# Will this change to a Trainium2 kernel pass its check?

The kernel runs 3 model parts in a row (loftr, wavlm, wan) on the 8 cores of one Trainium2 chip. It is written with Tile and Bass and kept as a source tree under src/, which a build step joins into one file. The check builds it, runs it in the instruction-level simulator with the race detector on, and compares the outputs with a reference. The source before the change passes.

## The change

~~~diff
--- a/src/common/fmnorm.py
+++ b/src/common/fmnorm.py
@@ -5,7 +5,7 @@
         Buf(f"{name}_xb", (P, kt, t), BF16, stage, stage),
         Buf(f"{name}_c", (P, kt, t), F32, stage, stage),
         Buf(f"{name}_sq", (P, kt, t), BF16, stage, stage),
-        Buf(f"{name}_r", (P, 2, t), F32, stage, stage),
+        Buf(f"{name}_r", (P, t), F32, stage, stage),
     ]
 def feature_sum(k, src, what):
     kt, t = src.shape[1], src.shape[2]
@@ -20,29 +20,33 @@
 def inv_root(k, out, total, n, eps):
     k.nc.scalar.activation(out=out, in_=total, func=ACT.Ln, scale=1.0 / n, bias=k.consts.scalar[eps])
     k.nc.scalar.activation(out=out, in_=out, func=ACT.Exp, scale=-0.5)
+def halves(kt):
+    return slice(0, kt // 2), slice(kt // 2, kt)
 def layernorm(k, name, x, out, eps, gain=None, bias=None, xb=None, wide=None, fill=()):
     nc, (kt, t) = k.nc, x.shape[1:]
     n = kt * P
     c, sq, r = (k.tile(f"{name}_{s}") for s in ("c", "sq", "r"))
     if xb is None:
         xb = k.tile(f"{name}_xb")[:]
-        nc.scalar.copy(out=xb, in_=x)
+        for s in halves(kt):
+            nc.scalar.copy(out=xb[:, s, :], in_=x[:, s, :])
     total = feature_sum(k, xb, "sum")
     for work in fill[:1]:
         work()
-    nc.vector.scalar_tensor_tensor(out=c[:], in0=across(total[:], kt), scalar=-1.0 / n, in1=x, op0=ALU.mult, op1=ALU.add)
-    nc.scalar.activation(out=sq[:], in_=c[:], func=ACT.Square)
+    for s in halves(kt):
+        nc.vector.scalar_tensor_tensor(out=c[:, s, :], in0=across(total[:], kt // 2), scalar=-1.0 / n, in1=x[:, s, :], op0=ALU.mult, op1=ALU.add)
+        nc.scalar.activation(out=sq[:, s, :], in_=c[:, s, :], func=ACT.Square)
     total = feature_sum(k, sq[:], "sqs")
     for work in fill[1:]:
         work()
-    inv_root(k, r[:, 0, :], total[:], n, eps)
+    inv_root(k, r[:], total[:], n, eps)
     if gain is None:
-        nc.vector.tensor_tensor(out=out, in0=c[:], in1=across(r[:, 0, :], kt), op=ALU.mult)
+        for s in halves(kt):
+            nc.vector.tensor_tensor(out=out[:, s, :], in0=c[:, s, :], in1=across(r[:], kt // 2), op=ALU.mult)
         return
-    nc.vector.tensor_tensor(out=c[:], in0=c[:], in1=across(r[:, 0, :], kt), op=ALU.mult)
-    first = out if wide is None else wide
     for i in range(kt):
-        nc.vector.tensor_scalar(out=first[:, i, :], in0=c[:, i, :], scalar1=gain[:, i : i + 1], scalar2=bias[:, i : i + 1], op0=ALU.mult, op1=ALU.add)
+        nc.vector.scalar_tensor_tensor(out=c[:, i, :], in0=c[:, i, :], scalar=gain[:, i : i + 1], in1=r[:], op0=ALU.mult, op1=ALU.mult)
+        nc.scalar.activation(out=out[:, i, :], in_=c[:, i, :], func=ACT.Identity, bias=bias[:, i : i + 1])
     if wide is not None:
-        nc.scalar.copy(out=out, in_=wide)
+        nc.gpsimd.tensor_tensor(out=wide, in0=c[:], in1=down(bias, t), op=ALU.add)
 
--- a/src/common/order.py
+++ b/src/common/order.py
@@ -1,8 +1,14 @@
 from src.common.kernel import F32, P
 def stage(k):
     k.tc.no_sync_barrier()
-def warm(k, n):
-    ps = k.spare.tile([P, 512], F32, "warm")
+def warm(k, n, behind=None):
+    rhs = k.consts.table if behind is None else behind
+    ps = k.spare.tile([P, rhs.shape[1]], F32, "warm")
     for _ in range(n):
-        k.nc.tensor.matmul(ps[:], k.consts.ones, k.consts.table, start=True, stop=True)
+        k.nc.tensor.matmul(ps[:], k.consts.ones[0 : rhs.shape[0], :], rhs, start=True, stop=True)
+def flat(tile, n=512):
+    view = tile[:]
+    if len(view.shape) == 3:
+        view = view.rearrange("p a b -> p (a b)")
+    return view[:, 0:n]
 
--- a/src/common/stream.py
+++ b/src/common/stream.py
@@ -9,7 +9,7 @@
     queue: str = "sync"
 def short(dst, src):
     n = src.shape[-1]
-    if len(src.shape) == 1 or n <= RUN:
+    if len(src.shape) < 3 or n <= RUN:
         return [(dst, src)]
     lead = (slice(None),) * (len(src.shape) - 1)
     return [(dst[(*lead, slice(a, min(a + RUN, n)))], src[(*lead, slice(a, min(a + RUN, n)))]) for a in range(0, n, RUN)]
--- a/src/common/tokenmlp.py
+++ b/src/common/tokenmlp.py
@@ -10,6 +10,13 @@
             for j, (lhsT, rhs) in enumerate(pairs):
                 k.mark = k.nc.tensor.matmul(ps[:, i, :], lhsT, rhs, start=j == 0, stop=j == len(pairs) - 1)
         done(a, ps)
+def adding(k, out, res):
+    def done(a, ps):
+        m = ps.shape[1]
+        for s in (slice(0, m // 2), slice(m // 2, m)):
+            to = slice(a + s.start, a + s.stop)
+            k.nc.vector.tensor_tensor(out=out[:, to, :], in0=ps[:, s, :], in1=res[:, to, :], op=ALU.add)
+    return done
 def cols(w, kt, n):
     return w[:, kt, n * P : (n + 1) * P]
 def gelu_into(k, pre, hid, bias):
--- a/src/loftr/plan.py
+++ b/src/loftr/plan.py
@@ -24,11 +24,11 @@
         Buf("l_p1", (P, TILES, T), BF16, "l.attn", "l.attn"),
         Buf("l_send", (WIDE, 8, OWN), BF16, "l.attn", "l.attn"),
         Buf("l_got", (WIDE, 8, OWN), BF16, "l.attn", "l.proj"),
-        Buf("l_wo", (WIDE, 8, KT * P), BF16, "l.attn", "l.proj"),
+        Buf("l_wo", (WIDE, 8, KT * P), BF16, "start", "l.proj"),
         Buf("l_x1", (P, KT, OWN), F32, "l.proj", "l.mlp"),
         Buf("l_h2", (P, KT, OWN), BF16, "l.proj", "l.mlp"),
         Buf("l_wup", (P, KT, HIDDEN), BF16, "start", "l.mlp"),
-        Buf("l_wdn", (P, HIDDEN // P, KT * P), BF16, "l.proj", "l.mlp"),
+        Buf("l_wdn", (P, HIDDEN // P, KT * P), BF16, "start", "l.mlp"),
         Buf("l_pre", (P, HIDDEN // P, OWN), F32, "l.mlp", "l.mlp"),
         Buf("l_hid", (P, HIDDEN // P, OWN), BF16, "l.mlp", "l.mlp"),
         Buf("l_y", (P, KT, HEAD), BF16, "l.mlp", "w.proj"),
@@ -43,10 +43,10 @@
     def rows(name):
         return lambda k, t: [(t[:], k.ins[name].rearrange("(kt p) c -> p kt c", p=P))]
     return [
-        *(Load(f"l_in{i}", x_rows(i), "scalar") for i in range(TILES)),
+        *(Load(f"l_in{i}", x_rows(i)) for i in range(TILES)),
         Load("l_wqkv", lambda k, t: headsplit.weight_pieces(k, t, D, *(k.ins[f"loftr_w_{c}"] for c in "qkv"))),
         Load("l_own", own_rows),
-        Load("l_wo", lambda k, t: headsplit.head_rows(t[0:D], k.ins["loftr_w_o"], D) + headsplit.half_rows(t[D:WIDE], k.ins["loftr_w_o"], D), "scalar"),
+        Load("l_wo", lambda k, t: headsplit.head_rows(t[0:D], k.ins["loftr_w_o"], D) + headsplit.half_rows(t[D:WIDE], k.ins["loftr_w_o"], D)),
         Load("l_wup", rows("loftr_w_mup")),
         Load("l_wdn", rows("loftr_w_mdown")),
     ]
--- a/src/loftr/tail.py
+++ b/src/loftr/tail.py
@@ -7,10 +7,7 @@
     got, wo, x1 = k.tile("l_got"), k.tile("l_wo"), k.tile("l_x1")
     def pairs(n):
         return ((wo[:, r, n * P : (n + 1) * P], got[:, r, :]) for r in range(8))
-    def done(a, ps):
-        span = slice(a, a + ps.shape[1])
-        k.nc.vector.tensor_tensor(out=x1[:, span, :], in0=ps[:], in1=k.tile("l_res")[:, span, :], op=ALU.add)
-    tokenmlp.project(k, pairs, KT, OWN, done)
+    tokenmlp.project(k, pairs, KT, OWN, tokenmlp.adding(k, x1, k.tile("l_res")))
     fmnorm.layernorm(k, "l_ln2", x1[:], k.tile("l_h2")[:], EPS, cols["g_m"], cols["b_m"], fill=fill)
 def mlp(k, cols):
     h, wup, wdn, hid = k.tile("l_h2"), k.tile("l_wup"), k.tile("l_wdn"), k.tile("l_hid")
--- a/src/schedule.py
+++ b/src/schedule.py
@@ -3,7 +3,7 @@
 from src.common.arena import Arena, Banks
 from src.common.exchange import Exchange
 from src.common.kernel import Kernel
-from src.common.order import stage, warm
+from src.common.order import flat, stage, warm
 from src.common.stream import Stream
 from src.loftr import attention as l_attention
 from src.loftr import norm as l_norm
@@ -49,14 +49,12 @@
     stage(k)
     l_attention.project(k, cols)
     stage(k)
-    k.stream.at("l.attn", k.mark)
     gate = l_attention.run(k)
     stage(k)
     k.stream.at("l.proj", gate)
-    warm(k, 14)
-    l_tail.project(k, cols, fill=[lambda: warm(k, 3), lambda: warm(k, 3)])
+    warm(k, 16, flat(k.tile("l_send")))
+    l_tail.project(k, cols, fill=[lambda: warm(k, 5), lambda: warm(k, 6)])
     stage(k)
-    k.stream.at("l.mlp", k.mark)
     l_tail.mlp(k, cols)
     k.gate = l_tail.hand_over(k)
 def wavlm(k):
@@ -68,27 +66,26 @@
     n_modulation.silu(k, k.n_cols)
     w_attention.bias_tiles(k)
     stage(k)
-    warm(k, 16)
+    warm(k, 20, flat(k.tile("l_y"), 384))
     w_attention.project(k, cols)
     stage(k)
-    k.stream.at("w.attn", k.mark)
     gate = w_attention.run(k)
     stage(k)
     k.stream.at("w.proj", gate)
     l_tail.output(k)
-    warm(k, 12)
-    w_tail.project(k, cols, fill=[lambda: warm(k, 3), lambda: n_modulation.make(k, k.n_cols, 0)])
+    n_modulation.make(k, k.n_cols, 0)
+    warm(k, 12, flat(k.tile("w_send")))
+    w_tail.project(k, cols, fill=[lambda: warm(k, 5), lambda: warm(k, 6)])
     stage(k)
-    k.stream.at("w.mlp", k.mark)
     w_tail.up(k, cols)
     stage(k)
     n_modulation.derive_first(k)
     n_weights.effective(k)
     w_tail.down_and_add(k)
     stage(k)
-    w_tail.norm(k, cols, fill=[lambda: warm(k, 3), lambda: n_weights.biases(k, k.n_cols)])
+    w_tail.norm(k, cols, fill=[lambda: warm(k, 5), lambda: n_weights.biases(k, k.n_cols)])
     stage(k)
-    k.gate = n_tail.first_norm(k, fill=[lambda: warm(k, 3), lambda: n_memory.turn(k)])
+    k.gate = n_tail.first_norm(k, fill=[lambda: warm(k, 5), lambda: n_memory.turn(k)])
 def wan(k):
     cols = k.n_cols
     stage(k)
@@ -112,19 +109,18 @@
     n_modulation.derive_others(k, cols)
     n_tail.residual(k)
     n_memory.scale(k)
-    warm(k, 12)
+    warm(k, 12, flat(k.tile("n_sendB")))
     stage(k)
     n_tail.project(k)
     stage(k)
-    k.stream.at("n.query", k.mark)
-    n_tail.queries(k, cols)
+    n_tail.queries(k, cols, fill=lambda: warm(k, 6))
     stage(k)
     n_cross.run(k)
     stage(k)
-    n_tail.output(k, cols, fill=[lambda: warm(k, 3), lambda: warm(k, 6)])
+    n_tail.output(k, cols, fill=[lambda: warm(k, 5), lambda: warm(k, 8)])
     stage(k)
     w_tail.store_output(k)
-    warm(k, 12)
+    warm(k, 16, flat(k.tile("n_h")))
     n_mlp.up(k, cols)
     stage(k)
     n_mlp.down_parts(k)
--- a/src/wan/mlp.py
+++ b/src/wan/mlp.py
@@ -36,6 +36,6 @@
             k.nc.tensor.matmul(ps[:], k.consts.eye, got[:, j, r], start=r == 0, stop=r == 7)
         k.nc.vector.tensor_tensor(out=t[:, span, :], in0=ps[:], in1=down(gate[:, span], OWN), op=ALU.mult)
         k.nc.vector.tensor_tensor(out=y[:, span, :], in0=t[:, span, :], in1=x2[:, span, :], op=ALU.add)
-    collect(k, "n", y[:])
-    store(k, "n", k.outs[2])
+        collect(k, f"n{j}", y[:, span, :])
+        store(k, f"n{j}", k.outs[2][:, j * PER * P : (j + 1) * PER * P])
 
--- a/src/wan/plan.py
+++ b/src/wan/plan.py
@@ -8,8 +8,8 @@
 QKV = 4 * D + WIDE
 def early():
     return [
-        Buf("n_wmod0", (P, KT, MODS[0] * P), BF16, "w.proj", "w.mlp"),
-        Buf("n_wmod1", (P, KT, MODS[1] * P), BF16, "n.qkv", "n.rope"),
+        Buf("n_wmod0", (P, KT, MODS[0] * P), BF16, "w.qkv", "w.mlp"),
+        Buf("n_wmod1", (P, KT, MODS[1] * P), BF16, "w.proj", "n.rope"),
         Buf("n_silu", (P, KT), BF16, "w.qkv", "n.rope"),
         Buf("n_modown0", (P, MODS[0]), F32, "w.proj", "w.mlp"),
         Buf("n_modown1", (P, MODS[1]), F32, "n.rope", "n.attn"),
@@ -17,10 +17,10 @@
         Buf("n_mod1", (P, 8, MODS[1]), F32, "n.rope", "n.out"),
         *(Buf(f"n_modx{i}", (P, KT), F32, "n.attn" if i else "w.proj", "n.out") for i in range(4)),
         Buf("n_shift", (P, KT), BF16, "w.proj", "n.qkv"),
-        Buf("n_mem", (P, KT * P), BF16, "w.mlp", "n.qkv"),
+        Buf("n_mem", (P, KT * P), BF16, "w.proj", "n.qkv"),
         Buf("n_memT", (P, KT, P), BF16, "w.norm", "n.qkv"),
-        Buf("n_wck", (P, KT, GROUP * D), BF16, "w.mlp", "n.qkv"),
-        Buf("n_wcv", (P, KT, GROUP * D), BF16, "w.mlp", "n.qkv"),
+        Buf("n_wck", (P, KT, GROUP * D), BF16, "w.proj", "n.qkv"),
+        Buf("n_wcv", (P, KT, GROUP * D), BF16, "w.proj", "n.qkv"),
         Buf("n_bcv", (1, GROUP * D), BF16, "start", "n.qkv"),
         Buf("n_bv", (1, WIDE), BF16, "start", "n.qkv"),
         Buf("n_bveff", (1, WIDE), BF16, "w.norm", "n.qkv"),
@@ -33,7 +33,7 @@
         Buf("n_ckr", (P, 2, P), F32, "n.proj", "n.proj"),
         Buf("n_ck", (P, 8, GROUP, P), BF16, "n.rope", "n.cross"),
         Buf("n_cv", (P, 8, GROUP * D), BF16, "n.rope", "n.cross"),
-        Buf("n_trig", (P, 2, TILES, D // 2), BF16, "w.mlp", "n.qkv"),
+        Buf("n_trig", (P, 2, TILES, D // 2), BF16, "w.proj", "n.qkv"),
         Buf("n_trig2", (P, 2, TILES, D // 2, 2), BF16, "n.qkv", "n.qkv"),
         Buf("n_cos", (P, T), BF16, "n.qkv", "n.rope"),
         Buf("n_sin", (P, T), BF16, "n.qkv", "n.rope"),
@@ -68,7 +68,7 @@
     pairs = HEADS // 2
     return [
         Buf("n_woA", (D, 8, F), BF16, "n.qkv", "n.proj"),
-        Buf("n_woB", (D // 2, 8, F), BF16, "n.rope", "n.proj"),
+        Buf("n_woB", (D // 2, 8, F), BF16, "n.qkv", "n.proj"),
         Buf("n_wcq", (P, KT, F), BF16, "n.rope", "n.proj"),
         Buf("n_wco", (P, KT, F), BF16, "n.proj", "n.co"),
         Buf("n_res", (P, KT, OWN), F32, "n.proj", "n.proj"),
@@ -86,14 +86,14 @@
         Buf("n_x2", (P, KT, OWN), F32, "n.co", "n.out"),
         Buf("n_h", (P, KT, OWN), BF16, "n.co", "n.up"),
         Buf("n_hT", (P, SENDS, 8, KT // SENDS, OWN), BF16, "n.co", "n.up"),
-        Buf("n_wup", (P, KT, UP), BF16, "n.query", "n.up"),
-        Buf("n_wdn", (P, len(UP_TILES), F), BF16, "n.query", "n.down"),
+        Buf("n_wup", (P, KT, UP), BF16, "n.proj", "n.up"),
+        Buf("n_wdn", (P, len(UP_TILES), F), BF16, "n.proj", "n.down"),
         Buf("n_hid", (P, len(UP_TILES), T), BF16, "n.up", "n.down"),
         Buf("n_part", (P, SENDS, 8, KT // SENDS, OWN), BF16, "n.down", "n.out"),
         Buf("n_parts", (P, SENDS, 8, KT // SENDS, OWN), BF16, "n.down", "n.out"),
         Buf("n_y", (P, KT, OWN), BF16, "n.out", "n.out"),
         Buf("n_ysum", (P, KT, OWN), F32, "n.out", "n.out"),
-    ] + fmnorm.plan("n_ln1", HALF, OWN, "w.norm") + fmnorm.plan("n_ln2", KT, OWN, "n.co") + collect.plan("n", OWN, KT, "n.out", "n.out")
+    ] + fmnorm.plan("n_ln1", HALF, OWN, "w.norm") + fmnorm.plan("n_ln2", KT, OWN, "n.co") + [b for i in range(SENDS) for b in collect.plan(f"n{i}", OWN, KT // SENDS, "n.out", "n.out")]
 def buffers():
     return early() + attention() + tail() + vectors.plan("n", 104, "start", "w.qkv", "n.out")
 def mod_slice(k, group):
@@ -102,7 +102,10 @@
 def mod_columns(k, tile, group):
     return [(tile[:], k.ins["wan_w_mod"][:, mod_slice(k, group)].rearrange("(kt p) c -> p kt c", p=P))]
 def first_loads():
-    return [Load("n_wmod0", lambda k, t: mod_columns(k, t, 0))]
+    return [
+        Load("n_wmod0", lambda k, t: mod_columns(k, t, 0)),
+        Load("n_wraw", lambda k, t: headsplit.weight_pieces(k, t, D, *(k.ins[f"wan_w_{c}"] for c in "qkv"))),
+    ]
 def loads():
     def rows(name):
         return lambda k, t: [(t[:], k.ins[name].rearrange("(kt p) c -> p kt c", p=P))]
@@ -111,14 +114,13 @@
     def down_rows(k, t):
         return [(t[0:n, i, :], k.ins["wan_w_down"][a : a + n, :]) for i, (a, n) in enumerate(UP_TILES)]
     return [
-        Load("n_wraw", lambda k, t: headsplit.weight_pieces(k, t, D, *(k.ins[f"wan_w_{c}"] for c in "qkv"))),
         Load("n_trig", trig),
         Load("n_mem", lambda k, t: [(t[:], k.ins["wan_mem"][:, :])]),
         Load("n_wck", rows("wan_w_ck")),
         Load("n_wcv", rows("wan_w_cv")),
         Load("n_wmod1", lambda k, t: mod_columns(k, t, 1)),
         Load("n_woA", lambda k, t: headsplit.head_rows(t[:], k.ins["wan_w_o"], D)),
-        Load("n_woB", lambda k, t: headsplit.half_rows(t[:], k.ins["wan_w_o"], D), "scalar"),
+        Load("n_woB", lambda k, t: headsplit.half_rows(t[:], k.ins["wan_w_o"], D)),
         Load("n_wcq", rows("wan_w_cq")),
         Load("n_wco", rows("wan_w_co")),
         Load("n_wup", rows("wan_w_up")),
--- a/src/wan/tail.py
+++ b/src/wan/tail.py
@@ -25,23 +25,22 @@
         k.nc.vector.tensor_tensor(out=x1[:, span, :], in0=x1[:, span, :], in1=res[:, span, :], op=ALU.add)
         k.nc.scalar.copy(out=k.tile("n_x1b")[:, span, :], in_=x1[:, span, :])
     tokenmlp.project(k, pairs, KT, OWN, done)
-def queries(k, cols):
+def queries(k, cols, fill):
     x, w, raw, sq, r, q = (k.tile(n) for n in ("n_x1b", "n_wcq", "n_cqraw", "n_cqsq", "n_cqr", "n_cq"))
     def done(a, ps):
         span = slice(a, a + ps.shape[1])
         k.nc.vector.tensor_tensor(out=raw[:, span, :], in0=ps[:], in1=down(cols["b_cq"][:, span], OWN), op=ALU.add)
         k.nc.scalar.activation(out=sq[:, span, :], in_=raw[:, span, :], func=ACT.Square)
     tokenmlp.project(k, lambda n: [(tokenmlp.cols(w, i, n), x[:, i, :]) for i in range(KT)], KT, OWN, done)
-    inv_root(k, r[:], feature_sum(k, sq[:], "cq")[:], F, EPS)
+    total = feature_sum(k, sq[:], "cq")
+    fill()
+    inv_root(k, r[:], total[:], F, EPS)
     k.nc.vector.scalar_tensor_tensor(out=raw[:], in0=raw[:], scalar=SCALE, in1=across(r[:], KT), op0=ALU.mult, op1=ALU.mult)
     k.nc.vector.tensor_tensor(out=q[:], in0=raw[:], in1=down(cols["g_cqn"], OWN), op=ALU.mult)
 def output(k, cols, fill=()):
     mix, w, x1, x2 = k.tile("n_cmix"), k.tile("n_wco"), k.tile("n_x1"), k.tile("n_x2")
     k.nc.gpsimd.tensor_tensor(out=x1[:], in0=x1[:], in1=down(cols["b_co"], OWN), op=ALU.add)
-    def done(a, ps):
-        span = slice(a, a + ps.shape[1])
-        k.nc.vector.tensor_tensor(out=x2[:, span, :], in0=ps[:], in1=x1[:, span, :], op=ALU.add)
-    tokenmlp.project(k, lambda n: [(tokenmlp.cols(w, i, n), mix[:, i, :]) for i in range(KT)], KT, OWN, done)
+    tokenmlp.project(k, lambda n: [(tokenmlp.cols(w, i, n), mix[:, i, :]) for i in range(KT)], KT, OWN, tokenmlp.adding(k, x2, x1))
     fmnorm.layernorm(k, "n_ln2", x2[:], k.tile("n_h")[:], EPS, derived(k, GAIN2), mod(k, SHIFT2), fill=fill)
     per, every, own = KT // SENDS, k.tile("n_hT"), k.tile("n_h")
     return k.exchange.together(*(gathering(every[:, i], own[:, i * per : (i + 1) * per, :], "R p k c -> S p R k c") for i in range(SENDS)))
--- a/src/wavlm/plan.py
+++ b/src/wavlm/plan.py
@@ -10,9 +10,9 @@
     b = [
         Buf("w_xT", (P, 8, KT, OWN), BF16, "l.mlp", "w.qkv"),
         Buf("w_xP", (P, KT, T), BF16, "w.qkv", "w.qkv"),
-        Buf("w_wqkv", (P, KT, 4 * D + WIDE), BF16, "l.proj", "w.qkv"),
+        Buf("w_wqkv", (P, KT, 4 * D + WIDE), BF16, "start", "w.qkv"),
         Buf("w_bv", (1, WIDE), BF16, "start", "w.qkv"),
-        Buf("w_hankel", (P, 2, 3 * P), BF16, "l.proj", "w.qkv"),
+        Buf("w_hankel", (P, 2, 3 * P), BF16, "start", "w.qkv"),
         Buf("w_bias", (P, 2, 2, BLOCK), BF16, "w.qkv", "w.attn"),
         Buf("w_q", (P, T), BF16, "w.qkv", "w.attn"),
         Buf("w_k", (P, T), BF16, "w.qkv", "w.attn"),
@@ -21,7 +21,7 @@
         Buf("w_p1", (P, BLOCK // P, T), BF16, "w.attn", "w.attn"),
         Buf("w_send", (WIDE, T), BF16, "w.attn", "w.attn"),
         Buf("w_got", (WIDE, 8, OWN), BF16, "w.attn", "w.proj"),
-        Buf("w_wo", (WIDE, 8, KT * P), BF16, "l.mlp", "w.proj"),
+        Buf("w_wo", (WIDE, 8, KT * P), BF16, "l.proj", "w.proj"),
         Buf("w_res", (P, KT, OWN), F32, "w.qkv", "w.proj"),
         Buf("w_x1", (P, KT, OWN), F32, "w.proj", "w.proj"),
         Buf("w_x2", (P, KT, OWN), F32, "w.proj", "w.mlp"),
@@ -32,9 +32,9 @@
         Buf("w_y", (P, KT, OWN), BF16, "w.norm", "n.proj"),
     ]
     for i in range(UP_PARTS):
-        b.append(Buf(f"w_wup{i}", (P, KT, HIDDEN // UP_PARTS), BF16, ("l.mlp", "w.qkv", "w.qkv")[i], "w.mlp"))
+        b.append(Buf(f"w_wup{i}", (P, KT, HIDDEN // UP_PARTS), BF16, ("l.proj", "l.proj", "w.qkv")[i], "w.mlp"))
     for i in range(DOWN_PARTS):
-        b.append(Buf(f"w_wdn{i}", (P, HIDDEN // P, KT * P // DOWN_PARTS), BF16, ("w.attn", "w.proj", "w.proj")[i], "w.mlp"))
+        b.append(Buf(f"w_wdn{i}", (P, HIDDEN // P, KT * P // DOWN_PARTS), BF16, ("w.qkv", "w.proj", "w.proj")[i], "w.mlp"))
     b += attend.plan("w", TILES, D, "w.attn") + softmax.plan("w", TILES, BLOCK, "w.attn", biased=True) + fmnorm.plan("w_ln1", KT, OWN, "w.proj")
     b += fmnorm.plan("w_ln2", KT, OWN, "w.norm") + collect.plan("w", OWN, KT, "n.proj", "n.up")
     return b + vectors.plan("w", 72, "start", "w.qkv", "w.mlp")
@@ -56,7 +56,7 @@
     out = [
         Load("w_wqkv", lambda k, t: headsplit.weight_pieces(k, t, D, *(k.ins[f"wavlm_w_{c}"] for c in "qkv"))),
         Load("w_hankel", hankel),
-        Load("w_wo", lambda k, t: headsplit.head_rows(t[0:D], k.ins["wavlm_w_o"], D) + headsplit.half_rows(t[D:WIDE], k.ins["wavlm_w_o"], D), "scalar"),
+        Load("w_wo", lambda k, t: headsplit.head_rows(t[0:D], k.ins["wavlm_w_o"], D) + headsplit.half_rows(t[D:WIDE], k.ins["wavlm_w_o"], D)),
     ]
     out += [Load(f"w_wup{i}", block("wavlm_w_up", i, UP_PARTS)) for i in range(UP_PARTS)]
     return out + [Load(f"w_wdn{i}", block("wavlm_w_down", i, DOWN_PARTS)) for i in range(DOWN_PARTS)]
--- a/src/wavlm/tail.py
+++ b/src/wavlm/tail.py
@@ -4,17 +4,12 @@
 from src.common.kernel import ALU, P
 from src.wavlm.config import EPS, HIDDEN, KT, OWN
 from src.wavlm.plan import DOWN_PARTS, UP_PARTS
-def added(k, out, res):
-    def done(a, ps):
-        span = slice(a, a + ps.shape[1])
-        k.nc.vector.tensor_tensor(out=out[:, span, :], in0=ps[:], in1=res[:, span, :], op=ALU.add)
-    return done
 def residual(k, cols):
     k.nc.vector.tensor_tensor(out=k.tile("w_res")[:], in0=k.tile("l_y")[:], in1=down(cols["b_o"], OWN), op=ALU.add)
 def project(k, cols, fill=()):
     got, wo, x1 = k.tile("w_got"), k.tile("w_wo"), k.tile("w_x1")
     pairs = lambda n: ((wo[:, r, n * P : (n + 1) * P], got[:, r, :]) for r in range(8))
-    tokenmlp.project(k, pairs, KT, OWN, added(k, x1, k.tile("w_res")))
+    tokenmlp.project(k, pairs, KT, OWN, tokenmlp.adding(k, x1, k.tile("w_res")))
     fmnorm.layernorm(k, "w_ln1", x1[:], k.tile("w_h")[:], EPS, cols["g_a"], cols["b_a"], wide=k.tile("w_x2")[:], fill=fill)
 def up(k, cols):
     h, x2 = k.tile("w_h"), k.tile("w_x2")
@@ -25,7 +20,7 @@
 def down_and_add(k):
     hid, downs, few = k.tile("w_hid"), [k.tile(f"w_wdn{i}") for i in range(DOWN_PARTS)], KT // DOWN_PARTS
     pairs = lambda n: ((tokenmlp.cols(downs[n // few], i, n % few), hid[:, i, :]) for i in range(HIDDEN // P))
-    tokenmlp.project(k, pairs, KT, OWN, added(k, k.tile("w_x3"), k.tile("w_x2")))
+    tokenmlp.project(k, pairs, KT, OWN, tokenmlp.adding(k, k.tile("w_x3"), k.tile("w_x2")))
 def norm(k, cols, fill=()):
     fmnorm.layernorm(k, "w_ln2", k.tile("w_x3")[:], k.tile("w_y")[:], EPS, cols["g_m"], cols["b_m"], fill=fill)
 def output(k):
~~~

## Review

The diff changes lifetimes of many Buf entries, moves loads between queues, and replaces one collect.plan named n by several per-part ones in src/wan/plan.py. The first question is how src/schedule.py orders stages, stream gates and warm calls around these changes.

~~~text
$ cat -n src/schedule.py | sed -n '1,80p'
1	from contextlib import ExitStack
2	from src.common import consts, headsplit
3	from src.common.arena import Arena, Banks
4	from src.common.exchange import Exchange
5	from src.common.kernel import Kernel
6	from src.common.order import stage, warm
7	from src.common.stream import Stream
8	from src.loftr import attention as l_attention
9	from src.loftr import norm as l_norm
10	from src.loftr import plan as l_plan
11	from src.loftr import tail as l_tail
12	from src.wan import attention as n_attention
13	from src.wan import cross as n_cross
14	from src.wan import memory as n_memory
15	from src.wan import mlp as n_mlp
16	from src.wan import modulation as n_modulation
17	from src.wan import plan as n_plan
18	from src.wan import rope as n_rope
19	from src.wan import tail as n_tail
20	from src.wan import weights as n_weights
21	from src.wavlm import attention as w_attention
22	from src.wavlm import plan as w_plan
23	from src.wavlm import tail as w_tail
24	STAGES = ["first", "start", "l.norm", "l.qkv", "l.attn", "l.proj", "l.mlp", "w.qkv", "w.attn", "w.proj", "w.mlp", "w.norm"]
25	STAGES += ["n.qkv", "n.rope", "n.attn", "n.proj", "n.query", "n.cross", "n.co", "n.up", "n.down", "n.out"]
26	def run(tc, ins, outs):
27	    with ExitStack() as stack:
28	        k = Kernel(tc, ins, outs)
29	        bufs = consts.plan("first", "n.out") + l_plan.buffers() + w_plan.buffers() + n_plan.buffers()
30	        k.arena = Arena(k, bufs, STAGES, stack)
31	        k.banks, k.spare = Banks(k.arena, range(0, 6), "m"), Banks(k.arena, (6, 7), "s")
32	        k.stream, k.exchange = Stream(k, l_plan.loads() + n_plan.first_loads() + w_plan.loads() + n_plan.loads()), Exchange(k)
33	        k.stream.at("first")
34	        k.nc.scalar.preload_act_table_set("natural_log_exp_and_others")
35	        k.consts = consts.Consts(k)
36	        loftr(k)
37	        wavlm(k)
38	        wan(k)
39	def loftr(k):
40	    k.l_cols = cols = l_plan.columns(k)
41	    headsplit.value_row(k, "l_bv", k.ins["loftr_b_v"], l_plan.D)
42	    k.stream.at("start")
43	    k.w_cols, k.n_cols = w_plan.columns(k), n_plan.columns(k)
44	    headsplit.value_row(k, "w_bv", k.ins["wavlm_b_v"], w_plan.D)
45	    headsplit.value_row(k, "n_bv", k.ins["wan_b_v"], n_plan.D)
46	    k.stream.small("n_bcv", [(k.tile("n_bcv")[:], k.ins["wan_b_cv"].rearrange("(o n) -> o n", o=1))])
47	    stage(k)
48	    l_norm.run(k, cols)
49	    stage(k)
50	    l_attention.project(k, cols)
51	    stage(k)
52	    k.stream.at("l.attn", k.mark)
53	    gate = l_attention.run(k)
54	    stage(k)
55	    k.stream.at("l.proj", gate)
56	    warm(k, 14)
57	    l_tail.project(k, cols, fill=[lambda: warm(k, 3), lambda: warm(k, 3)])
58	    stage(k)
59	    k.stream.at("l.mlp", k.mark)
60	    l_tail.mlp(k, cols)
61	    k.gate = l_tail.hand_over(k)
62	def wavlm(k):
63	    stage(k)
64	    cols = k.w_cols.turn()
65	    k.n_cols.turn()
66	    k.stream.at("w.qkv", k.gate)
67	    w_tail.residual(k, cols)
68	    n_modulation.silu(k, k.n_cols)
69	    w_attention.bias_tiles(k)
70	    stage(k)
71	    warm(k, 16)
72	    w_attention.project(k, cols)
73	    stage(k)
74	    k.stream.at("w.attn", k.mark)
75	    gate = w_attention.run(k)
76	    stage(k)
77	    k.stream.at("w.proj", gate)
78	    l_tail.output(k)
79	    warm(k, 12)
80	    w_tail.project(k, cols, fill=[lambda: warm(k, 3), lambda: n_modulation.make(k, k.n_cols, 0)])
~~~

src/schedule.py lines 51-77 show that stream gates sit beside stages, and the diff deletes several k.stream.at calls; memory comes from Arena (line 30) and Banks (line 31). This read asks how the arena places the Buf lifetimes changed by the diff.

~~~text
$ cat -n src/common/arena.py | sed -n '1,80p'
1	from dataclasses import dataclass
2	from concourse import bass, mybir
3	from src.common.kernel import BF16, F32
4	BANKS, BANK_BYTES = 8, 2048
5	SBUF_BYTES = 204 * 1024
6	SIZES = {F32: 4, BF16: 2, mybir.dt.int32: 4}
7	@dataclass
8	class Buf:
9	    name: str
10	    shape: tuple
11	    dtype: object
12	    born: str
13	    dies: str
14	    offset: int = -1
15	    @property
16	    def bytes(self):
17	        n = SIZES[self.dtype]
18	        for d in self.shape[1:]:
19	            n *= d
20	        return (n + 31) // 32 * 32
21	def first_fit(bufs, at):
22	    done = []
23	    for b in bufs:
24	        rivals = [d for d in done if at[d.born] <= at[b.dies] and at[b.born] <= at[d.dies]]
25	        spots = [0] + sorted(d.offset + d.bytes for d in rivals)
26	        b.offset = next(s for s in spots if all(s + b.bytes <= d.offset or d.offset + d.bytes <= s for d in rivals))
27	        done.append(b)
28	    return max(b.offset + b.bytes for b in done)
29	def place(bufs, stages):
30	    at = {s: i for i, s in enumerate(stages)}
31	    assert all(at[b.born] <= at[b.dies] for b in bufs), [b for b in bufs if at[b.born] > at[b.dies]]
32	    area = lambda b: b.bytes * (at[b.dies] - at[b.born] + 1)
33	    keys = [lambda b: -b.bytes, lambda b: -area(b), lambda b: (-(b.bytes // 8192), at[b.born]), lambda b: (-(b.bytes // 8192), -at[b.dies])]
34	    orders = [sorted(bufs, key=key) for key in keys]
35	    best = min(range(len(orders)), key=lambda i: first_fit(orders[i], at))
36	    peak = first_fit(orders[best], at)
37	    assert peak <= SBUF_BYTES, f"the plan needs {peak} bytes"
38	    return peak
39	class Arena:
40	    def __init__(self, k, bufs, stages, stack):
41	        names = [b.name for b in bufs]
42	        assert len(set(names)) == len(names), [n for n in names if names.count(n) > 1]
43	        self.peak = place(bufs, stages)
44	        self.bufs, self.tiles = {b.name: b for b in bufs}, {}
45	        self.pool = stack.enter_context(k.tc.tile_pool(name="arena", bufs=1))
46	        self.psum = stack.enter_context(k.tc.tile_pool(name="banks", bufs=1, space=bass.MemoryType.PSUM))
47	    def tile(self, name):
48	        if name not in self.tiles:
49	            b = self.bufs[name]
50	            self.tiles[name] = self.pool.tile(list(b.shape), b.dtype, name=name, tag=name, offset=b.offset)
51	        return self.tiles[name]
52	class Banks:
53	    def __init__(self, arena, banks, label):
54	        self.arena, self.banks, self.label, self.n = arena, list(banks), label, 0
55	    def tile(self, shape, dtype=F32, what="ps"):
56	        bank = self.banks[self.n % len(self.banks)]
57	        self.n += 1
58	        name = f"{self.label}_{what}_{self.n}"
59	        return self.arena.psum.tile(list(shape), dtype, name=name, tag=name, offset=bank * BANK_BYTES)
~~~

The diff widens the test in short() of src/common/stream.py, and src/schedule.py drops several k.stream.at calls. This read asks when a load is issued by Stream, which gate and queue it takes, and what happens to a load whose stage has no at call.

~~~text
$ cat -n src/common/stream.py | sed -n '1,70p'
1	from dataclasses import dataclass
2	from concourse import mybir
3	DEPTH = 5
4	RUN = 256
5	@dataclass
6	class Load:
7	    name: str
8	    pieces: object
9	    queue: str = "sync"
10	def short(dst, src):
11	    n = src.shape[-1]
12	    if len(src.shape) == 1 or n <= RUN:
13	        return [(dst, src)]
14	    lead = (slice(None),) * (len(src.shape) - 1)
15	    return [(dst[(*lead, slice(a, min(a + RUN, n)))], src[(*lead, slice(a, min(a + RUN, n)))]) for a in range(0, n, RUN)]
16	class Stream:
17	    def __init__(self, k, loads):
18	        self.k, self.loads, self.count = k, loads, 0
19	        self.ring = [k.tc.alloc_semaphore(f"stream{i}") for i in range(DEPTH)]
20	    def at(self, stage, gate=None):
21	        for load in self.loads:
22	            if self.k.arena.bufs[load.name].born == stage:
23	                self.issue(load, gate)
24	                gate = None
25	    def small(self, name, pieces, queue="sync"):
26	        self.section(name, self.k.tile(name), pieces, self.k.tc.alloc_semaphore(name), None, queue)
27	    def issue(self, load, gate=None):
28	        tile = self.k.tile(load.name)
29	        self.section(load.name, tile, list(load.pieces(self.k, tile)), self.ring[self.count % DEPTH], gate, load.queue)
30	        self.count += 1
31	    def section(self, name, tile, pieces, sem, gate, queue):
32	        pieces = [cut for piece in pieces for cut in short(*piece)]
33	        with self.k.tc.tile_critical(name=f"load_{name}", done={(sem, 16 * len(pieces)): [tile[:]]}) as section:
34	            if gate is not None:
35	                info = mybir.DependencyInfo(mybir.DependencyClass.Sync, mybir.DependencyReason.DATA)
36	                self.k.tc.add_manual_dep(section, gate.ins.name, info, reason="queue policy")
37	            for dst, src in pieces:
38	                engine = "sync" if src.regs_read() else queue
39	                getattr(self.k.nc, engine).dma_start(out=dst, in_=src).then_inc(sem, 16)
~~~

src/common/arena.py places a range by stage lifetime and asserts a peak; src/common/stream.py lines 20-31 issue a load only if an at call names its born stage, over a ring of 5 semaphores, and line 33 hands tile_critical the semaphore count for the tile. This grep asks which at calls, collect functions and k.mark or k.gate uses exist, and whether every new born stage keeps its call.

~~~text
$ grep -rnE 'stream\.at\(|collect\b|k\.mark|k\.gate|DEPTH|n_wraw|store\(|preload|"n_h"|tile_critical|add_manual_dep' src
src/wan/tail.py:45:    fmnorm.layernorm(k, "n_ln2", x2[:], k.tile("n_h")[:], EPS, derived(k, GAIN2), mod(k, SHIFT2), fill=fill)
src/wan/tail.py:46:    per, every, own = KT // SENDS, k.tile("n_hT"), k.tile("n_h")
src/wan/mlp.py:1:from src.common.collect import collect, store
src/wan/mlp.py:39:    collect(k, "n", y[:])
src/wan/mlp.py:40:    store(k, "n", k.outs[2])
src/wan/plan.py:2:from src.common import attend, collect, fmnorm, headsplit, softmax, vectors
src/wan/plan.py:40:        Buf("n_wraw", (P, KT, QKV), BF16, "w.proj", "n.qkv"),
src/wan/plan.py:87:        Buf("n_h", (P, KT, OWN), BF16, "n.co", "n.up"),
src/wan/plan.py:96:    ] + fmnorm.plan("n_ln1", HALF, OWN, "w.norm") + fmnorm.plan("n_ln2", KT, OWN, "n.co") + collect.plan("n", OWN, KT, "n.out", "n.out")
src/wan/plan.py:114:        Load("n_wraw", lambda k, t: headsplit.weight_pieces(k, t, D, *(k.ins[f"wan_w_{c}"] for c in "qkv"))),
src/wan/attention.py:36:            k.mark = k.nc.tensor.matmul(out, q[:, t * P : (t + 1) * P], kk[:], start=True, stop=True)
src/wan/weights.py:5:    raw, tmp, eff, gain = k.tile("n_wraw"), k.tile("n_wtmp"), k.tile("n_weff"), derived(k, GAIN1)
src/wan/weights.py:11:    raw, shift, out, gain = k.tile("n_wraw"), k.tile("n_shift"), k.tile("n_bias"), k.tile("n_gain")
src/wavlm/tail.py:2:from src.common.collect import collect, store
src/wavlm/tail.py:32:    collect(k, "w", k.tile("w_y")[:])
src/wavlm/tail.py:34:    store(k, "w", k.outs[1])
src/wavlm/plan.py:2:from src.common import attend, collect, fmnorm, headsplit, softmax, vectors
src/wavlm/plan.py:39:    b += fmnorm.plan("w_ln2", KT, OWN, "w.norm") + collect.plan("w", OWN, KT, "n.proj", "n.up")
src/wavlm/attention.py:27:            k.mark = k.nc.tensor.matmul(out, q[rows, t * P : (t + 1) * P], kk[rows, keys], start=True, stop=True)
src/schedule.py:33:        k.stream.at("first")
src/schedule.py:34:        k.nc.scalar.preload_act_table_set("natural_log_exp_and_others")
src/schedule.py:42:    k.stream.at("start")
src/schedule.py:52:    k.stream.at("l.attn", k.mark)
src/schedule.py:55:    k.stream.at("l.proj", gate)
src/schedule.py:59:    k.stream.at("l.mlp", k.mark)
src/schedule.py:61:    k.gate = l_tail.hand_over(k)
src/schedule.py:66:    k.stream.at("w.qkv", k.gate)
src/schedule.py:74:    k.stream.at("w.attn", k.mark)
src/schedule.py:77:    k.stream.at("w.proj", gate)
src/schedule.py:82:    k.stream.at("w.mlp", k.mark)
src/schedule.py:91:    k.gate = n_tail.first_norm(k, fill=[lambda: warm(k, 3), lambda: n_memory.turn(k)])
src/schedule.py:96:    k.gate = n_memory.share(k)
src/schedule.py:99:    k.stream.at("n.qkv", k.gate)
src/schedule.py:102:    k.stream.at("n.rope", gate)
src/schedule.py:110:    k.stream.at("n.proj", gate)
src/schedule.py:119:    k.stream.at("n.query", k.mark)
src/common/stream.py:3:DEPTH = 5
src/common/stream.py:19:        self.ring = [k.tc.alloc_semaphore(f"stream{i}") for i in range(DEPTH)]
src/common/stream.py:29:        self.section(load.name, tile, list(load.pieces(self.k, tile)), self.ring[self.count % DEPTH], gate, load.queue)
src/common/stream.py:33:        with self.k.tc.tile_critical(name=f"load_{name}", done={(sem, 16 * len(pieces)): [tile[:]]}) as section:
(50 lines in all)
~~~

The diff splits the collect and store at the end of src/wan/mlp.py into one pair per part, with tiles planned by collect.plan of src/common/collect.py. This read asks which tiles, dimensions and queue collect and store use, and whether a name or an output slice can be shared between parts.

~~~text
$ cat -n src/common/collect.py | sed -n '1,40p'
1	from src.common.arena import Buf
2	from src.common.kernel import BF16, CORES, P
3	from src.common.matmul import chunks, transpose
4	def plan(name, own, kt, first, last):
5	    rows = Buf(f"{name}_rowsout", (own, kt * P), BF16, first, last)
6	    return [rows, Buf(f"{name}_all", (own, CORES - 1, kt * P), BF16, first, last)]
7	def collect(k, name, y, stream="zero"):
8	    kt, own = y.shape[1], y.shape[2]
9	    rows, others = k.tile(f"{name}_rowsout"), k.tile(f"{name}_all")
10	    for a, n in chunks(kt, 8):
11	        ps = k.banks.tile([own, n * P], BF16, "rows")
12	        for i in range(n):
13	            transpose(k, ps[:, i * P : (i + 1) * P], y[:, a + i, :])
14	        k.nc.scalar.copy(out=rows[:, a * P : (a + n) * P], in_=ps[:])
15	    k.exchange.to_zero(others[:], rows[:], stream)
16	def store(k, name, out, cuts=None):
17	    mine, others = k.tile(f"{name}_rowsout"), k.tile(f"{name}_all")
18	    for rows, own in cuts or [(slice(0, out.shape[0]), slice(0, mine.shape[0]))]:
19	        dst = out[rows, :].rearrange("(r c) f -> c r f", r=CORES)
20	        k.nc.sync.dma_start(out=dst[:, 0, :], in_=mine[own], cond=k.zero)
21	        k.nc.sync.dma_start(out=dst[:, 1:, :], in_=others[own], cond=k.zero)
~~~

The diff's n_sendB, l_send and the k.exchange.together call lie around the exchange, imported at src/schedule.py line 4. This read asks which semaphores the exchange waits on.

~~~text
$ cat -n src/common/exchange.py | sed -n '1,75p'
1	from contextlib import contextmanager
2	from concourse import mybir
3	from concourse.libnrt import PhysicalAddress, get_dma_mask_from_physical, logical_to_physical_core_id
4	from src.common.kernel import CORES, EVERY
5	NODE = 128
6	ARMS = 2 * NODE
7	def gathering(dst, src, pattern):
8	    return dst, src, {"repeat": pattern}
9	def scattering(dst, src, pattern):
10	    return dst, src, {"rearrange": pattern}
11	class Round:
12	    def __init__(self, cc):
13	        self.cc, self.n = cc, 0
14	    def send(self, transfer):
15	        dst, src, pattern = transfer
16	        sem = self.cc.sems[self.n]
17	        self.n += 1
18	        inc = self.cc.remote_dma_broadcast_einops(dst, src, remote_sem=sem, **pattern)
19	        self.cc.wait_inc(sem, inc, acquire=[dst])
20	class Exchange:
21	    def __init__(self, k):
22	        self.k = k
23	    @contextmanager
24	    def round(self, dsts, bulk=False):
25	        stream = "bulk" if bulk else None
26	        with self.k.tc.collective(replica_groups=EVERY, shared_outs=list(dsts), sems=len(dsts), stream=stream) as cc:
27	            yield Round(cc)
28	    def together(self, *transfers, bulk=False):
29	        with self.round([t[0] for t in transfers], bulk) as r:
30	            for t in transfers:
31	                r.send(t)
32	        return r.cc.last_trigger
33	    def gather(self, dst, src, pattern, bulk=False):
34	        return self.together(gathering(dst, src, pattern), bulk=bulk)
35	    def scatter(self, dst, src, pattern):
36	        return self.together(scattering(dst, src, pattern))
37	    def to_zero(self, dst, src, stream="zero"):
38	        with self.k.tc.collective(replica_groups=EVERY, shared_outs=[dst], sems=1, stream=stream) as cc:
39	            for arm in self.k.tc.SwitchCoreId([mybir.EngineType.Pool], n=ARMS):
40	                rank = arm.logical % CORES
41	                first = arm.logical - rank
42	                there, mask = self._route(first, rank, arm.node_id_4)
43	                if rank:
44	                    cc.remote_dma(dst[:, rank - 1], src, remote_sem=cc.sems[0], pid=there.pnc, routing_id=there.rid, dma_engine_mask=mask)
45	                else:
46	                    cc.wait_entry_barrier(synchronizes=[dst])
47	                    total = sum(self._route(first, r, arm.node_id_4)[1].bit_count() for r in range(1, CORES))
48	                    cc.wait_inc(cc.sems[0], total, acquire=[dst])
49	    def _route(self, first, rank, node):
50	        here, there = (logical_to_physical_core_id(core, node) for core in (first + rank, first))
51	        return PhysicalAddress.from_phys(there, node_id=node), get_dma_mask_from_physical(here, there)
~~~

src/common/exchange.py lines 37-48 show that in to_zero rank 0 alone waits for arrivals, and src/common/collect.py line 15 puts it on stream zero; the src grep showed at calls for l.proj, w.qkv, w.proj, n.qkv and n.proj. This grep asks where the library allocates and reuses the semaphores of collectives on one stream.

~~~text
$ grep -rnE 'def (collective|wait_entry_barrier|wait_inc|remote_dma|tile_critical)\b|entry_barrier|class .*[Cc]ollective|stream_sems|collective_sem' lib/concourse
(library or docs, not printed)
~~~

The grep named lib/concourse/tile.py line 2112, where the ring is the larger of collective_sem_count and the slots asked for, and line 2266, collective; the constructor default of 8 sits at lib/concourse/tile_rust.pyi line 551. This read asks what decides when one slot of that ring may be reused by another to_zero.

~~~text
$ cat -n lib/concourse/tile.py | sed -n '2090,2169p'
(library or docs, not printed)
~~~

lib/concourse/tile.py line 2266 is collective, which both Exchange.round and Exchange.to_zero enter with a stream argument. This read asks what its text says of streams and entry barriers.

~~~text
$ cat -n lib/concourse/tile.py | sed -n '2266,2345p'
(library or docs, not printed)
~~~

lib/concourse/tile.py lines 2124-2128 advance the ring by the slots taken; lines 2337-2345 tie barrier semaphores to groups plus stream. This read asks whether two successive collectives on stream zero can mix entry barrier signals when alternate_barrier_sems is false.

~~~text
$ cat -n lib/concourse/tile.py | sed -n '2345,2424p'
(library or docs, not printed)
~~~

lib/concourse/tile.py lines 2363-2367 ask for alternating barrier semaphores when a body's transfers leave cores untied; src/common/exchange.py line 38 passes no such flag. The diff moves collect and store into a loop. This read asks what stands between two passes, and whether another exchange ties the cores there.

~~~text
$ cat -n src/wan/mlp.py | sed -n '1,40p'
1	from src.common.collect import collect, store
2	from src.common.exchange import scattering
3	from src.common.fmnorm import down
4	from src.common.kernel import ACT, ALU, F32, P
5	from src.wan.config import GATE2, KT, OWN, SENDS, UP_TILES
6	from src.wan.modulation import BIAS2, derived, mod
7	PER = KT // SENDS
8	def up(k, cols):
9	    h, w, hid = k.tile("n_hT"), k.tile("n_wup"), k.tile("n_hid")
10	    ps = [k.banks.tile([n, 8, OWN], F32, "up") for _, n in UP_TILES]
11	    for i in range(KT):
12	        for t, (a, n) in enumerate(UP_TILES):
13	            k.nc.tensor.matmul(ps[t][:], w[:, i, a : a + n], h[:, i // PER, :, i % PER, :], start=i == 0, stop=i == KT - 1)
14	    for t, (a, n) in enumerate(UP_TILES):
15	        bias = cols["b_up"][0:n, t : t + 1]
16	        k.nc.scalar.activation(out=hid[0:n, t, :], in_=ps[t][:].rearrange("p r c -> p (r c)"), func=ACT.Gelu_apprx_tanh, bias=bias)
17	def down_parts(k):
18	    w, hid, part, got = k.tile("n_wdn"), k.tile("n_hid"), k.tile("n_part"), k.tile("n_parts")
19	    with k.exchange.round([got[:, j] for j in range(SENDS)]) as r:
20	        for c in range(KT):
21	            ps = k.banks.tile([P, 8, OWN], F32, "down")
22	            for i, (_, n) in enumerate(UP_TILES):
23	                out = ps[:].rearrange("p s c -> p (s c)")
24	                k.nc.tensor.matmul(out, w[0:n, i, c * P : (c + 1) * P], hid[0:n, i, :], start=i == 0, stop=i == len(UP_TILES) - 1)
25	            evacuate = k.nc.scalar.copy if c % 2 else k.nc.vector.tensor_copy
26	            evacuate(out=part[:, c // PER, :, c % PER, :], in_=ps[:])
27	            if c % PER == PER - 1:
28	                r.send(scattering(got[:, c // PER], part[:, c // PER], "R p S n c -> S p R n c"))
29	def finish(k):
30	    got, x2, y, gate, t = k.tile("n_parts"), k.tile("n_x2"), k.tile("n_y"), mod(k, GATE2), k.tile("n_ysum")
31	    k.nc.gpsimd.tensor_tensor(out=x2[:], in0=x2[:], in1=down(derived(k, BIAS2), OWN), op=ALU.add)
32	    for j in range(SENDS):
33	        span = slice(j * PER, (j + 1) * PER)
34	        ps = k.banks.tile([P, PER, OWN], F32, "sum")
35	        for r in range(8):
36	            k.nc.tensor.matmul(ps[:], k.consts.eye, got[:, j, r], start=r == 0, stop=r == 7)
37	        k.nc.vector.tensor_tensor(out=t[:, span, :], in0=ps[:], in1=down(gate[:, span], OWN), op=ALU.mult)
38	        k.nc.vector.tensor_tensor(out=y[:, span, :], in0=t[:, span, :], in1=x2[:, span, :], op=ALU.add)
39	    collect(k, "n", y[:])
40	    store(k, "n", k.outs[2])
~~~

lib/concourse/tile.py lines 2422-2424 say which arrivals the ready signal of a later collective awaits. This read asks for the code behind that comment, which bears on whether a sending rank that awaits no arrivals may signal the second entry barrier while a peer still counts the first.

~~~text
$ cat -n lib/concourse/tile.py | sed -n '2424,2503p'
(library or docs, not printed)
~~~

That part shows that the ready signal carries collective wait slots and an issue order token, and with the diff the loop of finish in src/wan/mlp.py has nothing but local work between one part's collect and the next. That leaves untied entry barriers on stream zero. The remaining question is whether the check reports signals of a later barrier reaching the wait of an earlier one.

## Verdict

1. The change moves collect and store into the loop of finish (src/wan/mlp.py), so each part j opens its own to_zero collective on stream zero. Before, finish opened one.
2. src/common/exchange.py lines 38-48: ranks other than 0 only send and await no arrivals; rank 0 alone waits for arrivals. No alternate_barrier_sems is passed. lib/concourse/tile.py lines 2363-2367 ask for it when the transfers in the body leave any two cores of a replica group untied.
3. Before, the w and n collectives on this stream were separated by together and down_parts exchanges, which likely tied all cores. Between n0 and n1, finish has local work alone. The slot of n0, which the ready signal of n1 looks at through wait_slots (line 2425), carries no arrivals on a sending rank.
4. Outcome: a rank past barrier n0 can signal n1 while a peer still lacks one n0 signal. The peer's count is then met by different increments. This weighs most.
5. Separate rowsout and all tiles per part (collect.plan) keep names and memory apart. Load stages: l.attn, l.mlp, w.attn, w.mlp and n.query lose their at calls, and the births in the diff move to start, l.proj, w.qkv, w.proj, n.qkv and n.proj, which keep them.
6. Open: arena peak, the stream ring reuse with the new order, the evenness of HALF in halves(kt), bank reuse by warm, and the rest of the rule after line 2503. Each is weighed lower.

Forecast: semaphore race.

## The check

~~~text
tile_stack_loftr_wavlm_wan.py: 37 modules, 1422 lines
E   concourse.bass_interp.WorkerRaceCondition: Worker process crashed during simulation: 1 (exit code 1), 2 (exit code 1), 3 (exit code 1), 5 (exit code 1), 6 (exit code 1), 7 (exit code 1), 8 (exit code 1)
E   Worker 1 raised bass_rust.SemaphoreRace: core 6 (I-4239) increments semaphore 254:monotonic_254 from 48 to 50 and is ordered neither after Pool (I-3934)'s wait for it >= 48 nor after core 0 (I-3927) (incremented it to 34), core 4 (I-3927) (incremented it to 36), core 1 (I-3927) (incremented it to 38), core 6 (I-3927) (incremented it to 40), core 7 (I-3927) (incremented it to 42), core 5 (I-3927) (incremented it to 44), core 2 (I-3927) (incremented it to 46), core 3 (I-3927) (incremented it to 48), which that wait counted: on hardware it may land first and be what that wait saw instead.
E   (The other workers' errors are in this exception's `raised`, and on stderr.)
1 failed
~~~

## Finding the cause

The message names a semaphore race on monotonic_254, counts 48 and 50, between the increments I-3927, Pool's wait I-3934 and the increment I-4239. This grep asks how often the streams and SENDS occur in src and which settings of alternate_barrier_sems or collective_sem_count exist there.

~~~text
$ grep -rnE 'SENDS =|HALF =|^KT|KT =|alternate_barrier|collective_sem_count|stream=|bulk=True|collect\(k|to_zero|tile_pool|exchange\.(round|together|gather|scatter)' src
src/wan/config.py:3:KT, HALF, TILES, WIDE = F // P, F // P // 2, T // P, D + D // 2
src/wan/config.py:10:SENDS = 3
src/wan/tail.py:10:    return k.exchange.gather(k.tile("n_nT")[:], k.tile("n_n")[:], "R p k c -> S p R k c")
src/wan/tail.py:46:    return k.exchange.together(*(gathering(every[:, i], own[:, i * per : (i + 1) * per, :], "R p k c -> S p R k c") for i in range(SENDS)))
src/wan/mlp.py:19:    with k.exchange.round([got[:, j] for j in range(SENDS)]) as r:
src/wan/mlp.py:39:        collect(k, f"n{j}", y[:, span, :])
src/wan/memory.py:37:    return k.exchange.together(
src/wan/memory.py:41:        bulk=True,
src/wan/attention.py:21:    trigger = k.exchange.gather(k.tile("n_sumall")[:], sums[:], "R p i c -> S (R p) i c")
src/wan/attention.py:43:    return k.exchange.together(*(scattering(k.tile(f"n_got{s}")[:], k.tile(f"n_send{s}")[:], "R p (S c) -> S p R c") for s in "AB"))
src/wan/modulation.py:13:    k.exchange.gather(k.tile(f"n_mod{group}")[:], own[:], "R p c -> S p R c", bulk=True)
src/wavlm/config.py:3:KT, TILES, WIDE = F // P, T // P, D + D // 2
src/wavlm/tail.py:27:    collect(k, "w", k.tile("w_y")[:])
src/wavlm/attention.py:34:    return k.exchange.scatter(got[:], send[:], "R p (S c) -> S p R c")
src/common/arena.py:45:        self.pool = stack.enter_context(k.tc.tile_pool(name="arena", bufs=1))
src/common/arena.py:46:        self.psum = stack.enter_context(k.tc.tile_pool(name="banks", bufs=1, space=bass.MemoryType.PSUM))
src/common/collect.py:7:def collect(k, name, y, stream="zero"):
src/common/collect.py:15:    k.exchange.to_zero(others[:], rows[:], stream)
src/common/exchange.py:26:        with self.k.tc.collective(replica_groups=EVERY, shared_outs=list(dsts), sems=len(dsts), stream=stream) as cc:
src/common/exchange.py:37:    def to_zero(self, dst, src, stream="zero"):
src/common/exchange.py:38:        with self.k.tc.collective(replica_groups=EVERY, shared_outs=[dst], sems=1, stream=stream) as cc:
src/loftr/config.py:3:KT, TILES, WIDE = F // P, T // P, D + D // 2
src/loftr/tail.py:27:    return k.exchange.gather(k.tile("w_xT")[:], k.tile("l_y")[:], "R p k c -> S p R k c")
src/loftr/tail.py:31:    collect(k, "l", every[:])
src/loftr/attention.py:41:    return k.exchange.scatter(got[:], send[:], "R p S c -> S p R c")
~~~

The verdict message gives instruction numbers I-3934, I-3927 and I-4239 on monotonic_254 without source lines. This grep asks whether check.log prints the source places of those instructions, so that the collective that each belongs to is read and not guessed.

~~~text
$ grep -rnE 'I-3934|I-3927|I-4239|monotonic_254|exchange\.py|collect\.py' check.log
32:bass_rust.SemaphoreRace: core 6 (I-4239) increments semaphore 254:monotonic_254 from 48 to 50 and is ordered neither after Pool (I-3934)'s wait for it >= 48 nor after core 0 (I-3927) (incremented it to 34), core 4 (I-3927) (incremented it to 36), core 1 (I-3927) (incremented it to 38), core 6 (I-3927) (incremented i
48:bass_rust.SemaphoreRace: core 6 (I-4239) increments semaphore 254:monotonic_254 from 50 to 52 and is ordered neither after Pool (I-3933)'s wait for it >= 48 nor after core 4 (I-3927) (incremented it to 34), core 1 (I-3927) (incremented it to 36), core 0 (I-3927) (incremented it to 38), core 6 (I-3927) (incremented i
64:bass_rust.SemaphoreRace: core 7 (I-4239) increments semaphore 254:monotonic_254 from 50 to 52 and is ordered neither after Pool (I-3930)'s wait for it >= 48 nor after core 6 (I-3927) (incremented it to 34), core 4 (I-3927) (incremented it to 36), core 1 (I-3927) (incremented it to 38), core 0 (I-3927) (incremented i
80:bass_rust.SemaphoreRace: core 6 (I-4239) increments semaphore 254:monotonic_254 from 50 to 52 and is ordered neither after Pool (I-3931)'s wait for it >= 48 nor after core 4 (I-3927) (incremented it to 34), core 1 (I-3927) (incremented it to 36), core 0 (I-3927) (incremented it to 38), core 6 (I-3927) (incremented i
94:bass_rust.SemaphoreRace: Pool (I-3936) waits for semaphore $254 monotonic_254 >= 48, which can be met by core 1 (I-3927) (incremented it to 34), core 4 (I-3927) (incremented it to 36), core 0 (I-3927) (incremented it to 38), core 6 (I-3927) (incremented it to 40), core 7 (I-3927) (incremented it to 42), core 5 (I-39
110:bass_rust.SemaphoreRace: core 6 (I-4239) increments semaphore 254:monotonic_254 from 50 to 52 and is ordered neither after Pool (I-3932)'s wait for it >= 48 nor after core 4 (I-3927) (incremented it to 34), core 1 (I-3927) (incremented it to 36), core 0 (I-3927) (incremented it to 38), core 6 (I-3927) (incremented 
126:bass_rust.SemaphoreRace: core 6 (I-4239) increments semaphore 254:monotonic_254 from 50 to 52 and is ordered neither after Pool (I-3937)'s wait for it >= 48 nor after core 4 (I-3927) (incremented it to 34), core 1 (I-3927) (incremented it to 36), core 0 (I-3927) (incremented it to 38), core 6 (I-3927) (incremented 
141:E   Worker 1 raised bass_rust.SemaphoreRace: core 6 (I-4239) increments semaphore 254:monotonic_254 from 48 to 50 and is ordered neither after Pool (I-3934)'s wait for it >= 48 nor after core 0 (I-3927) (incremented it to 34), core 4 (I-3927) (incremented it to 36), core 1 (I-3927) (incremented it to 38), core 6 (I
~~~

With alternate_barrier_sems true, lib/concourse/tile.py lines 2417-2421 pick one half of the key's barrier semaphores and flip the choice for the next call. This grep asks where _barrier_keys and the library's own callers treat that flag against a separate stream, to choose between the two as the smallest cure.

~~~text
$ grep -rnE 'alternate_barrier_sems|def _barrier_keys' lib/concourse
(library or docs, not printed)
~~~

The greps showed SENDS is 3 at src/wan/config.py line 10, three collect callers (l, w and the n parts), monotonic_254 in each race line of check.log that was listed, and lib/concourse/tile.py line 1917 treating alternation with no stream apart. This read asks whether alternation on a named stream is allowed and what it costs.

~~~text
$ cat -n lib/concourse/tile.py | sed -n '1853,1932p'
(library or docs, not printed)
~~~

The key code (line 1892) doubles the barrier semaphores of a key with alternation and no entry, and refuses no named stream there, all to_zero calls passing through src/common/exchange.py line 38. The question for this run is whether two sets in turn remove the unordered signal on monotonic_254, with the collection still done per part.

The race detector names monotonic_254: Pool's I-3934 on worker 1 waits for 48, met by I-3927 from eight cores (34 to 48 by twos), and core 6's I-4239 adds 2 with no order behind that wait. Two per core times 8 cores is 16 per barrier, which fits three barriers by 48: likely the collectives l, w and n0. I-4239 is then likely n1's ready signal. The cause is src/common/exchange.py line 38: to_zero opens on stream zero with one barrier set, while its transfers go only to rank 0, so a sender may signal n1 before a peer has counted n0. The change's collect call inside finish's loop (src/wan/mlp.py line 39) made the collectives successive, with no exchange of all cores between them.

~~~diff
--- a/src/common/exchange.py
+++ b/src/common/exchange.py
@@ -35,7 +35,7 @@
     def scatter(self, dst, src, pattern):
         return self.together(scattering(dst, src, pattern))
     def to_zero(self, dst, src, stream="zero"):
-        with self.k.tc.collective(replica_groups=EVERY, shared_outs=[dst], sems=1, stream=stream) as cc:
+        with self.k.tc.collective(replica_groups=EVERY, shared_outs=[dst], sems=1, stream=stream, alternate_barrier_sems=True) as cc:
             for arm in self.k.tc.SwitchCoreId([mybir.EngineType.Pool], n=ARMS):
                 rank = arm.logical % CORES
                 first = arm.logical - rank
~~~

The kernel likely passes: n0 and n1 take different barrier semaphores, and n2 reuses n0's set only behind n1's barrier, which each core signals after its wait for n0. A further fault that this race had hidden from the run remains possible.

~~~text
tile_stack_loftr_wavlm_wan.py: 37 modules, 1422 lines
Relative error of output 0 in the simulator: 2.915e-03
Relative error of output 1 in the simulator: 8.237e-03
Relative error of output 2 in the simulator: 7.901e-03
1 passed
~~~

## Why

The change moved collect into the loop of finish in src/wan/mlp.py, so with SENDS at 3 three to_zero collectives follow each other on stream zero. In src/common/exchange.py ranks other than 0 send only to rank 0 and await no arrivals, so one may signal the next barrier before a peer has counted the last. The first run raised SemaphoreRace on monotonic_254: core 6's I-4239 was not ordered after Pool's wait for 48 on worker 1. That these are n1's signal and n0's wait is inferred from the counts, not printed. With alternate_barrier_sems=True as the sole edit, the check passed. The pattern: sends to core 0 on one barrier set held with an exchange among all cores between w and the single n, raced with parts following directly, and held with two sets in turn.

Read before the verdict: src/schedule.py:1-80, src/common/arena.py:1-80, src/common/stream.py:1-70, src/common/collect.py:1-40, src/common/exchange.py:1-75, lib/concourse/tile.py:2090-2169, lib/concourse/tile.py:2266-2345, lib/concourse/tile.py:2345-2424, src/wan/mlp.py:1-40, lib/concourse/tile.py:2424-2503.
